# Will this change to a Trainium2 kernel pass its check?

The kernel runs 3 model parts in a row (qformer, siglip, santa) on the 8 cores of one Trainium2 chip. It is written with Tile and Bass and kept as a source tree under src/, which a build step joins into one file. The check builds it, runs it in the instruction-level simulator with the race detector on, and compares the outputs with a reference. The source before the change passes.

## The change

~~~diff
--- a/src/common/attend.py
+++ b/src/common/attend.py
@@ -72,16 +72,16 @@
             ins = chain(nc, o[rows, cols], [(value(t), pT[:, u, t, :]) for t in range(tiles)])
         a = pe.did(ins)
         freed.append(finish(u, o, r, (inverse, a)))
-    n = len(units)
-    for step in range(n + 2):
+    n, lead = len(units), 1 if len(rings.rows) == 2 else 2
+    for step in range(n + lead + 1):
         if step < n:
             maxima(step)
         if fill:
             fill.pop(0)(s)
-        if 0 <= step - 1 < n:
-            weights(step - 1)
-        if 0 <= step - 2:
-            weigh(step - 2)
+        if 0 <= step - lead < n:
+            weights(step - lead)
+        if 0 <= step - lead - 1:
+            weigh(step - lead - 1)
     return freed[-1]
 class Scratch:
     def __init__(self, put):
--- a/src/common/ffn.py
+++ b/src/common/ffn.py
@@ -1,35 +1,37 @@
 from concourse import mybir
+from src.common.halves import spans
 from src.common.matmul import chain
 ACT = mybir.ActivationFunctionType
-def up(k, s, w, x, nb, blocks, bias, hid, banks):
+def up(k, s, w, x, blocks, bias, hid, banks):
     nc, pe, act = k.nc, s.pe, s.act
+    ps = [k.arena.bank(banks[m])[0:n, 0:256] for m, n in enumerate(blocks)]
     marks = []
-    for m, n in enumerate(blocks):
-        ps = k.arena.bank(banks[m % len(banks)])[0:n, 0:256]
-        if m >= len(banks):
-            pe.wait(marks[m - len(banks)])
-        a = pe.did(chain(nc, ps, [(w[:, j, 128 * m : 128 * m + n], x(j)) for j in range(nb)]))
-        act.wait(a)
-        marks.append(act.did(nc.scalar.activation(hid[0:n, m, :], ps, ACT.Gelu_apprx_tanh, bias=bias(m))))
+    for part, (lo, hi) in enumerate(spans(x.cuts)):
+        for m, n in enumerate(blocks):
+            ins = chain(nc, ps[m], [(w[:, j, 128 * m : 128 * m + n], x.block(j)) for j in range(lo, hi)], start=not part, stop=bool(part))
+            if part:
+                a = pe.did(ins)
+                act.wait(a)
+                marks.append(act.did(nc.scalar.activation(hid[0:n, m, :], ps[m], ACT.Gelu_apprx_tanh, bias=bias(m))))
+    s.hand(hid, marks[-1])
     return marks
-def down(k, s, w, hid, ready, nb, blocks, give, banks):
+def down(k, s, w, hid, ready, y, i, blocks, banks):
     nc, pe = k.nc, s.pe
-    out = give[:].rearrange("p s (j t) -> p j s t", t=32)
+    lo, hi = spans(y.cuts)[i]
+    out = y.give[i][:].rearrange("p s (j t) -> p j s t", t=32)
     marks = []
-    for i, j in enumerate(range(0, nb, 2)):
-        n = min(2, nb - j)
-        ps = k.arena.bank(banks[i % len(banks)])[:, 0 : 256 * n]
-        if i >= len(banks):
-            pe.wait(marks[i - len(banks)])
+    for turn, j in enumerate(range(lo, hi, 2)):
+        n = min(2, hi - j)
+        ps = k.arena.bank(banks[turn])[:, 0 : 256 * n]
         for e in range(n):
             for m, rows in enumerate(blocks):
-                if i == 0 and e == 0:
+                if ready and not turn and not e:
                     pe.wait(ready[m])
                 at = 128 * (j + e)
                 ins = nc.tensor.matmul(ps[:, 256 * e : 256 * e + 256], lhsT=w[0:rows, m, at : at + 128], rhs=hid[0:rows, m, :], start=m == 0, stop=m == len(blocks) - 1)
         a = pe.did(ins)
-        line, copy = (s.dve, nc.vector.tensor_copy) if i % 2 else (s.act, nc.scalar.copy)
+        line, copy = (s.dve, nc.vector.tensor_copy) if (turn + i) % 2 else (s.act, nc.scalar.copy)
         line.wait(a)
-        marks.append(line.did(copy(out[:, j : j + n, :, :], ps.rearrange("p (j s t) -> p j s t", j=n, t=32))))
-    return marks
+        marks.append(line.did(copy(out[:, j - lo : j - lo + n, :, :], ps.rearrange("p (j s t) -> p j s t", j=n, t=32))))
+    s.hand(y.give[i], *marks)
 
--- /dev/null
+++ b/src/common/halves.py
@@ -0,0 +1,36 @@
+from src.common.arena import BF
+def spans(cuts):
+    return list(zip(cuts, cuts[1:]))
+class Gathered:
+    def __init__(self, put, name, cuts, width, give=None):
+        self.name, self.cuts, self.width = name, cuts, width
+        self.give = give or [put(f"{name}_give{i}", [128, hi - lo, width], BF) for i, (lo, hi) in enumerate(spans(cuts))]
+        self.all = [put(f"{name}_all{i}", [128, 8, (hi - lo) * width], BF) for i, (lo, hi) in enumerate(spans(cuts))]
+    def names(self):
+        return [f"{self.name}_{i}" for i in range(2)]
+    def part(self, j):
+        return int(j >= self.cuts[1])
+    def block(self, j):
+        i = self.part(j)
+        return self.all[i][:].rearrange("p c (j t) -> p c j t", t=self.width)[:, :, j - self.cuts[i], :]
+    def own(self, j):
+        i = self.part(j)
+        return self.give[i][:, j - self.cuts[i], :]
+    def send(self, k):
+        for n, got, given in zip(self.names(), self.all, self.give):
+            k.x.gather(n, got[:], given[:].rearrange("p j t -> p (j t)"))
+class Scattered:
+    def __init__(self, put, name, cuts):
+        self.name, self.cuts = name, cuts
+        self.give, self.got = ([put(f"{name}_{n}{i}", [128, 8, 32 * (hi - lo)], BF) for i, (lo, hi) in enumerate(spans(cuts))] for n in ("give", "got"))
+    def names(self):
+        return [f"{self.name}_{i}" for i in range(2)]
+    def send(self, k, i):
+        k.x.scatter(self.names()[i], self.got[i][:], self.give[i][:])
+    def fold(self, k, s, bank):
+        ps = k.arena.bank(bank)[:, 0 : 32 * self.cuts[-1]]
+        for (lo, hi), got in zip(spans(self.cuts), self.got):
+            for c in range(8):
+                ins = k.nc.tensor.matmul(ps[:, 32 * lo : 32 * hi], lhsT=k.consts.ident[:], rhs=got[:, c, :], start=c == 0, stop=c == 7)
+        return ps.rearrange("p (j t) -> p j t", t=32), s.pe.did(ins)
+
--- a/src/common/matmul.py
+++ b/src/common/matmul.py
@@ -3,8 +3,4 @@
     for i, (lhsT, rhs) in enumerate(pairs):
         ins = nc.tensor.matmul(out, lhsT=lhsT, rhs=rhs, start=start and i == 0, stop=stop and i == last)
     return ins
-def blocks_of(x_all, width, j):
-    return x_all[:].rearrange("p c (j t) -> p c j t", t=width)[:, :, j, :]
-def fold(nc, ident, ps, got):
-    return chain(nc, ps, [(ident[:], got[:, c, :]) for c in range(8)])
 
--- a/src/common/norm.py
+++ b/src/common/norm.py
@@ -17,7 +17,7 @@
         ins = k.nc.vector.tensor_tensor(out, ps, xb[:], ALU.add)
         return (out, ins) if view is None else ins
     return make
-def layer_norm(k, s, x, ready, own, twice, width, eps, gain, bank, fill=()):
+def layer_norm(k, s, x, ready, own, twice, width, eps, gain, bank, cuts, emit, fill=()):
     nc, norm, ones = k.nc, k.norm, k.consts.ones
     pe, act, dve, pool = s.pe, s.act, s.dve, s.pool
     n = own + twice
@@ -57,5 +57,7 @@
     if fill:
         fill.pop(0)(s)
     dve.wait(a, g)
-    return out, dve.did(nc.vector.tensor_tensor(out, out, over(rstd, n), ALU.mult))
+    for lo, hi in zip(cuts, cuts[1:]):
+        part = out[:, lo:hi, :]
+        emit(lo, hi, part, dve.did(nc.vector.tensor_tensor(part, part, over(rstd, hi - lo), ALU.mult)))
 
--- a/src/qformer/cross_attention.py
+++ b/src/qformer/cross_attention.py
@@ -1,11 +1,11 @@
 from src.common.attend import attend
-from src.common.matmul import blocks_of, chain
+from src.common.matmul import chain
 from src.qformer import heads
 from src.qformer.config import SCALE
 from src.qformer.plan import CROSS
 def queries(k, s, p):
     ps = k.arena.bank(3)[:, 0:256]
-    a = s.pe.did(chain(k.nc, ps, [(p.w_cq[:, j, :], blocks_of(p.x_all[0], 32, j)) for j in range(6)]))
+    a = s.pe.did(chain(k.nc, ps, [(p.w_cq[:, j, :], p.x[0].block(j)) for j in range(6)]))
     heads.queries(k, s, p, ps, a, "q_b_cq", 1)
 def run(k, s, p):
     kT = p.kT[:].rearrange("p r c -> p (r c)")
--- a/src/qformer/layer.py
+++ b/src/qformer/layer.py
@@ -1,7 +1,6 @@
 from concourse import mybir
 from src.common.ffn import down, up
 from src.common.lines import Section
-from src.common.matmul import blocks_of, fold
 from src.common.out_proj import project
 from src.common.warm import warm
 from src.qformer import cross_attention, heads, inputs, memory, residual, self_attention
@@ -24,23 +23,23 @@
         memory.keys_out(k, s, p, 0, memory.keys(k, s, p, 0, range(4)))
         inputs.turn_own(k, s, p, 3, k.stack2.turn(k, s, 4))
     with Section(k, "q_out0") as s:
-        k.norm.meet(s, 1, 0, p.r, p.x_give, p.xb)
+        k.norm.meet(s, 1, 0, p.r, *p.x[0].give, p.xb)
         s.pe.meet(p.w_o, 0, 1, 2)
         ps, a = project(k, s, lambda c: p.w_o[:, c, :], lambda c: p.mix_got[0][:, c, :], 8, 6, 0)
         marks = []
         fill = [lambda s: memory.keys(k, s, p, 1, (0,)), lambda s: memory.keys(k, s, p, 1, (1,)), lambda s: marks.append(memory.keys(k, s, p, 1, (2, 3)))]
         residual.close(k, s, p, ps, (a,), ("q_g_a", "q_b_a", None), fill)
         memory.keys_out(k, s, p, 1, marks[-1])
-    k.x.gather("x0", p.x_all[0][:], p.x_give[:].rearrange("p j t -> p (j t)"))
+    p.x[0].send(k)
     k.x.scatter("k", p.kT[:], p.k_give[:])
 def cross_queries(k, p):
     with Section(k, "q_cross_q") as s:
         s.pe.meet(p.w_cq, 3)
         s.act.wait(heads.mask_bias(k, s, p, "q_b_cq", 1))
         memory.values(k, s, p, 0)
-        cross_attention.queries(k, s, p)
         memory.values(k, s, p, 1)
         s.hand(p.v_give, (s.act, s.act.n))
+        cross_attention.queries(k, s, p)
         s.dve.wait(k.stack3.turn(k, s, 4))
         s.dve.did(k.nc.vector.tensor_tensor(p.xb[:], p.xb[:], k.wide("q_b_co", 32), ALU.add))
     k.x.scatter("v", p.v[:], p.v_give[:])
@@ -53,30 +52,32 @@
     k.x.scatter("mix1", p.mix_got[1][:], p.mix_give[:])
 def second_out(k, p):
     with Section(k, "q_out1") as s:
-        k.norm.meet(s, 1, 0, p.r, p.x_give, p.xb)
+        k.norm.meet(s, 1, 0, p.r, *p.x[0].give, p.xb)
         s.pe.meet(p.w_co, 0, 1, 2)
         ps, a = project(k, s, lambda c: p.w_co[:, c, :], lambda c: p.mix_got[1][:, c, :], 8, 6, 0)
         fill = [lambda s: warm(k, 2), lambda s: warm(k, 3), lambda s: warm(k, 21)]
         residual.close(k, s, p, ps, (a,), ("q_g_c", "q_b_c", "q_b_down"), fill)
         k.nc.scalar.preload_act_table_set("gelu_apprx_tanh_and_others")
-    k.x.gather("x1", p.x_all[1][:], p.x_give[:].rearrange("p j t -> p (j t)"))
+    p.x[1].send(k)
 def ffn(k, p):
     with Section(k, "q_ffn") as s:
         s.pe.meet(p.w_up, p.w_down, *range(7))
-        s.act.meet(p.hid, p.y_give, 0, 1, 2, 3, 5)
-        s.dve.meet(p.y_give, 4, 6)
-        marks = up(k, s, p.w_up, lambda j: blocks_of(p.x_all[1], 32, j), 6, BLOCKS, lambda m: k.col("q_b_up", m), p.hid, (0, 1, 2))
+        s.act.meet(p.hid, *p.y.give, 0, 1, 2, 3)
+        s.dve.meet(*p.y.give, 4, 6)
+        marks = up(k, s, p.w_up, p.x[1], BLOCKS, lambda m: k.col("q_b_up", m), p.hid, (0, 1, 2))
         k.stack4.turn(k, s, 6)
-        marks = down(k, s, p.w_down, p.hid, marks, 6, BLOCKS, p.y_give, (3, 4, 5))
-        s.hand(p.y_give, *marks)
+        down(k, s, p.w_down, p.hid, marks, p.y, 0, BLOCKS, (3, 4))
+    p.y.send(k, 0)
+    with Section(k, "q_down") as s:
+        down(k, s, p.w_down, p.hid, [], p.y, 1, BLOCKS, (5,))
         k.nc.scalar.preload_act_table_set("natural_log_exp_and_others")
         warm(k, 16)
-    k.x.scatter("y", p.y_got[:], p.y_give[:])
+    p.y.send(k, 1)
 def close(k, s, p):
     k.norm.meet(s, 1, 0, 3, 4, p.r, p.xb, p.y0T)
     s.act.meet(4)
     s.pe.meet(*range(5))
-    ps = k.arena.bank(0)[:, 0:192]
-    a = s.pe.did(fold(k.nc, k.consts.ident, ps, p.y_got))
-    return residual.close(k, s, p, ps.rearrange("p (j t) -> p j t", t=32), (a,), ("q_g_m", "q_b_m", None), [lambda s: warm(k, 2), lambda s: warm(k, 3), lambda s: warm(k, 4)], end=True)
+    ps, a = p.y.fold(k, s, 0)
+    fill = [lambda s: warm(k, 2), lambda s: warm(k, 3), lambda s: warm(k, 4)]
+    return residual.close(k, s, p, ps, (a,), ("q_g_m", "q_b_m", None), fill, end=True)
 
--- a/src/qformer/plan.py
+++ b/src/qformer/plan.py
@@ -1,8 +1,10 @@
 from src.common.arena import BF, F32
 from src.common.attend import Rings
+from src.common.halves import Gathered, Scattered
 SELF = Rings(rows=(0, 1), shifted=(2, 3), sums=(5,), outputs=(4,))
-CROSS = Rings(rows=(0, 1), shifted=(2, 3), sums=(5,), outputs=(4, 6))
+CROSS = Rings(rows=(0, 1, 7), shifted=(2, 3), sums=(5,), outputs=(4, 6))
 MEMORY = (6, 5)
+CUTS = (0, 3, 6)
 class Plan:
     def __init__(self, m):
         p = m.early.put
@@ -33,11 +35,10 @@
         self.mix_got = [p(f"mix_got{n}", [128, 8, 32], BF) for n in (0, 1)]
         self.xb = p("xb", [128, 6, 32], F32)
         self.r = p("r", [128, 6, 32], F32)
-        self.x_give = p("x_give", [128, 6, 32], BF)
-        self.x_all = [p(f"x_all{n}", [128, 8, 6 * 32], BF) for n in (0, 1)]
+        x0 = Gathered(p, "x0", CUTS, 32)
+        self.x = [x0, Gathered(p, "x1", CUTS, 32, x0.give)]
         self.hid = p("hid", [128, 3, 256], BF)
-        self.y_give = p("y_give", [128, 8, 6 * 32], BF)
-        self.y_got = p("y_got", [128, 8, 6 * 32], BF)
+        self.y = Scattered(p, "y", (0, 4, 6))
     def shared(self):
-        return [self.kT, self.v, *self.mix_got, *self.x_all, self.y_got]
+        return [self.kT, self.v, *self.mix_got, *self.x[0].all, *self.x[1].all, *self.y.got]
 
--- a/src/qformer/residual.py
+++ b/src/qformer/residual.py
@@ -1,18 +1,24 @@
 from concourse import mybir
 from src.common.norm import layer_norm, total
+from src.qformer.plan import CUTS
 ALU = mybir.AluOpType
 def close(k, s, p, ps, ready, names, fill=(), end=False):
     nc, dve, wide = k.nc, s.dve, k.wide
     gain, bias, following = names
-    out, mark = layer_norm(k, s, total(k, ps, p.xb, p.r), ready, 6, 0, 32, 1e-5, lambda lo, hi: wide(gain, 32, lo, hi), 1, fill)
-    dve.wait(mark)
+    x = p.x[0]
+    def emit(lo, hi, part, mark):
+        dve.wait(mark)
+        if end:
+            return dve.did(nc.vector.tensor_tensor(p.y0T[:], part, wide(bias, 32), ALU.add))
+        give = x.give[x.part(lo)]
+        s.hand(give, dve.did(nc.vector.tensor_tensor(give[:], part, wide(bias, 32, lo, hi), ALU.add)))
+    cuts = (0, 6) if end else CUTS
+    layer_norm(k, s, total(k, ps, p.xb, p.r), ready, 6, 0, 32, 1e-5, lambda lo, hi: wide(gain, 32, lo, hi), 1, cuts, emit, fill)
     if end:
-        return dve.did(nc.vector.tensor_tensor(p.y0T[:], out, wide(bias, 32), ALU.add))
-    a = dve.did(nc.vector.tensor_tensor(p.x_give[:], out, wide(bias, 32), ALU.add))
-    s.hand(p.x_give, a)
+        return dve, dve.n
+    out = k.norm.out[:, 0:192].rearrange("p (j t) -> p j t", t=32)
     dve.did(nc.vector.tensor_tensor(p.xb[:], out, wide(bias, 32), ALU.add))
     if following:
         dve.settle()
         dve.did(nc.vector.tensor_tensor(p.xb[:], p.xb[:], wide(following, 32), ALU.add))
-    return a
 
--- a/src/santa/plan.py
+++ b/src/santa/plan.py
@@ -1,4 +1,6 @@
 from src.common.arena import BF, F32
+from src.common.halves import Gathered
+CUTS = (0, 8, 16)
 class Plan:
     def __init__(self, m):
         p = m.early.again().put
@@ -11,7 +13,7 @@
         p = m.last.put
         self.kT = p("t_kT", [128, 12, 321], BF)
         self.res_give, self.res_got = p("t_res_give", [128, 16 * 12], BF), p("t_res_got", [128, 8, 24], BF)
-        self.h_give, self.h_all = p("t_h_give", [128, 16, 12], BF), p("t_h_all", [128, 8, 192], BF)
+        self.h = Gathered(p, "t_h", CUTS, 12)
         self.q_give, self.q_got = p("t_q_give", [128, 8, 24], BF), p("t_q_got", [128, 16, 24], BF)
         self.v_new = p("t_v_new", [12, 128], BF)
         self.pT = p("t_pT", [81, 4, 192], BF)
@@ -20,5 +22,5 @@
         self.mix_give, self.mix_all = p("t_mix_give", [128, 192], BF), p("t_mix_all", [128, 8, 192], BF)
         self.y, self.y_all = p("t_y", [96, 256], BF), p("t_y_all", [96, 8, 256], BF)
     def shared(self):
-        return [self.res_got, self.h_all, self.q_got, self.mix_all, self.y_all]
+        return [self.res_got, *self.h.all, self.q_got, self.mix_all, self.y_all]
 
--- a/src/santa/projections.py
+++ b/src/santa/projections.py
@@ -1,15 +1,15 @@
 from concourse import mybir
-from src.common.matmul import blocks_of, chain
+from src.common.matmul import chain
 ALU = mybir.AluOpType
 ACT = mybir.ActivationFunctionType
 def new_token(k, s, p, dma):
     nc, pe = k.nc, s.pe
     ps = k.arena.bank(2)[:, 0:12]
-    a = pe.did(chain(nc, ps, [(p.w_k[:, j, :], p.h_give[:, j, :]) for j in range(16)]))
+    a = pe.did(chain(nc, ps, [(p.w_k[:, j, :], p.h.own(j)) for j in range(16)]))
     s.dve.wait(a)
     s.dve.did(nc.vector.tensor_scalar(p.kT[:, :, 320], ps, k.col("t_b_k"), None, ALU.add))
     ps = k.arena.bank(3)[0:12, 0:128]
-    chain(nc, ps, [(p.h_give[:, j, :], p.w_v[:, j, :]) for j in range(16)], stop=False)
+    chain(nc, ps, [(p.h.own(j), p.w_v[:, j, :]) for j in range(16)], stop=False)
     a = pe.did(nc.tensor.matmul(ps, lhsT=k.consts.ones[0:1, 0:12], rhs=p.rows[:, 0:128], start=False, stop=True))
     s.act.wait(a)
     a = s.act.did(nc.scalar.copy(p.v_new[:], ps))
@@ -21,7 +21,7 @@
     marks = []
     for h in range(2):
         ps = k.arena.bank(4 + h)[:, 0:96]
-        a = s.pe.did(chain(nc, ps, [(p.w_q[j // 8][:, j % 8, 128 * h : 128 * h + 128], blocks_of(p.h_all, 12, j)) for j in range(16)]))
+        a = s.pe.did(chain(nc, ps, [(p.w_q[j // 8][:, j % 8, 128 * h : 128 * h + 128], p.h.block(j)) for j in range(16)]))
         out, src = p.q_give[:, :, 12 * h : 12 * h + 12], ps.rearrange("p (c b) -> p c b", b=12)
         bias = k.col("t_b_q", h)
         if h:
--- a/src/santa/residual.py
+++ b/src/santa/residual.py
@@ -1,13 +1,16 @@
 from concourse import mybir
 from src.common.norm import layer_norm
+from src.santa.plan import CUTS
 ALU = mybir.AluOpType
 def enter(k, s, p, y1T, tokens):
     nc, wide = k.nc, k.wide
     first = tokens(0, 12)
-    out, a = layer_norm(k, s, y1T[:, :, 0:12], [first], 9, 7, 12, 1e-5, lambda lo, hi: wide("t_g_a", 12, lo, hi), 1, [lambda s: tokens(12, 32)])
-    s.dve.wait(a)
-    a = s.dve.did(nc.vector.tensor_tensor(p.h_give[:], out, wide("t_b_a", 12), ALU.add))
-    s.hand(p.h_give, a)
+    def emit(lo, hi, part, mark):
+        s.dve.wait(mark)
+        give = p.h.give[p.h.part(lo)]
+        s.hand(give, s.dve.did(nc.vector.tensor_tensor(give[:], part, wide("t_b_a", 12, lo, hi), ALU.add)))
+    fill = [lambda s: tokens(12, 32)]
+    layer_norm(k, s, y1T[:, :, 0:12], [first], 9, 7, 12, 1e-5, lambda lo, hi: wide("t_g_a", 12, lo, hi), 1, CUTS, emit, fill)
     s.pool.wait(first)
     give = p.res_give[:].rearrange("p (s b i) -> p i s b", b=12, i=2)
     for i, to, src in ((0, slice(0, 5), slice(0, 9, 2)), (0, slice(5, 8), slice(1, 6, 2)), (1, slice(0, 4), slice(1, 8, 2)), (1, slice(4, 8), slice(0, 7, 2))):
--- a/src/schedule.py
+++ b/src/schedule.py
@@ -21,7 +21,6 @@
 from src.siglip import residual as siglip_residual
 from src.siglip.pack import pack
 from src.siglip.plan import Plan as SiglipPlan
-NAMES = ("k", "v", "mix0", "x0", "mix1", "x1", "y", "y0", "s_x0", "s_mix", "s_x1", "s_y", "y1", "t_res", "t_h", "t_q", "t_mix", "t_y")
 class Memory:
     def __init__(self, a):
         self.kept = a.region("kept", 25 * 1024)
@@ -54,22 +53,24 @@
     with Section(k, "q_end") as sec:
         a = qformer.close(k, sec, p)
         siglip_residual.enter(k, sec, s, p.y0T, a)
-    k.x.gather("s_x0", s.x_all[0][:], siglip.flat(s.x_give))
+    s.x[0].send(k)
     natural(k, "y0_rows", p.y0T, p.y0, 6, (3,))
-    k.x.gather_rows("y0", k.y0_all[:, :], p.y0[:], behind=s.x_all[0])
+    k.x.gather_rows("y0", k.y0_all[:, :], p.y0[:], behind=s.x[0].all[1])
 def last(k, s, t):
     with Section(k, "s_end") as sec:
         santa_residual.enter(k, sec, t, s.y1T, siglip.close(k, sec, s))
-    k.x.gather("t_h", t.h_all[:], siglip.flat(t.h_give))
+    t.h.send(k)
     k.x.scatter("t_res", t.res_got[:], t.res_give[:].rearrange("p (s f) -> p s f", s=8))
     natural(k, "y1_rows", s.y1T, s.y1, 9, (4, 5))
-    k.x.gather_rows("y1", k.y1_all[:, :], s.y1[:], behind=t.h_all)
+    k.x.gather_rows("y1", k.y1_all[:, :], s.y1[:], behind=t.h.all[1])
 def run(tc, ins, outs):
     k = State(tc, ins, outs)
     m, st = k.memory, k.stream
     p, s, t = QformerPlan(m), SiglipPlan(m), SantaPlan(m)
     with tc.manual_schedule():
-        k.x = Exchanges(k, NAMES, [*p.shared(), *s.shared(), *t.shared(), k.y0_all, k.y1_all])
+        halves = [*p.x, p.y, *s.x, s.y, t.h]
+        names = ["k", "v", "mix0", "mix1", "y0", "s_mix", "y1", "t_res", "t_q", "t_mix", "t_y", *[n for h in halves for n in h.names()]]
+        k.x = Exchanges(k, names, [*p.shared(), *s.shared(), *t.shared(), k.y0_all, k.y1_all])
         setup(k, p)
         qformer_load.first(k, p, st)
         qformer.self_half(k, p)
@@ -88,27 +89,27 @@
         st.after(p.mix_got[1])
         qformer_load.ffn_weights(k, p, st)
         qformer.second_out(k, p)
-        st.after(p.x_all[1])
+        st.after(p.x[1].all[1])
         siglip_load.loads(k, s, st)
         qformer.ffn(k, p)
         pack(k, s)
-        st.after(p.y_got)
+        st.after(p.y.got[1])
         siglip_load.out_weights(k, s, st, slice(0, 4))
         between(k, p, s)
-        st.after(s.x_all[0])
+        st.after(s.x[0].all[1])
         siglip_load.out_weights(k, s, st, slice(4, 8))
         siglip_load.up_weights(k, s, st)
         siglip.attention(k, s)
         st.after(s.mix_got)
         siglip_load.down_weights(k, s, st)
         siglip.out(k, s)
-        st.after(s.x_all[1])
+        st.after(s.x[1].all[1])
         for name, tensor in (("k_past", t.k_nat), ("v_past", t.v_nat)):
             santa_load.cache(k, name, tensor, st)
         santa_load.loads(k, t, st, ("w_k", "w_v"))
         siglip.ffn(k, s)
         santa.turn_keys(k, t)
-        st.after(s.y_got)
+        st.after(s.y.got[1])
         santa_load.split(k, t, st, "w_q", t.w_q)
         last(k, s, t)
         store(k, k.outs[0], k.y0_all)
--- a/src/siglip/attention.py
+++ b/src/siglip/attention.py
@@ -1,24 +1,27 @@
 from concourse import mybir
 from src.common.arena import BF
 from src.common.attend import attend
-from src.common.matmul import blocks_of, chain
+from src.common.halves import spans
+from src.common.matmul import chain
 from src.siglip.config import SCALE
 from src.siglip.plan import ATTEND
 ALU = mybir.AluOpType
 ACT = mybir.ActivationFunctionType
 def project(k, s, p):
-    nc, pe = k.nc, s.pe
-    marks = []
-    for i, bank in enumerate((4, 5, 6, 3)):
-        ps = k.arena.bank(bank)[0:108, 0:256]
-        a = pe.did(chain(nc, ps, [(p.w_qkv[:, j, i, :], blocks_of(p.x_all[0], 32, j)) for j in range(9)]))
-        bias = k.col("s_pack", i, parts=108)
-        if i % 2:
-            s.act.wait(a)
-            marks.append(s.act.did(nc.scalar.activation(p.qk[:, i, :], ps, ACT.Identity, bias=bias)))
-        else:
-            s.dve.wait(a)
-            marks.append(s.dve.did(nc.vector.tensor_scalar(p.qk[:, i, :], ps, bias, None, ALU.add)))
+    nc, pe, x = k.nc, s.pe, p.x[0]
+    ps, marks = [k.arena.bank(bank)[0:108, 0:256] for bank in (4, 5, 6, 3)], []
+    for part, (lo, hi) in enumerate(spans(x.cuts)):
+        for i in range(4):
+            ins = chain(nc, ps[i], [(p.w_qkv[:, j, i, :], x.block(j)) for j in range(lo, hi)], start=not part, stop=bool(part))
+            if not part:
+                continue
+            a, bias = pe.did(ins), k.col("s_pack", i, parts=108)
+            if i % 2:
+                s.act.wait(a)
+                marks.append(s.act.did(nc.scalar.activation(p.qk[:, i, :], ps[i], ACT.Identity, bias=bias)))
+            else:
+                s.dve.wait(a)
+                marks.append(s.dve.did(nc.vector.tensor_scalar(p.qk[:, i, :], ps[i], bias, None, ALU.add)))
     return marks
 def turn_values(k, s, p, ready):
     ps = k.arena.bank(4, BF)[:, 0:352].rearrange("p (t i c) -> p t i c", t=2, c=44)
--- a/src/siglip/layer.py
+++ b/src/siglip/layer.py
@@ -1,7 +1,6 @@
 from concourse import mybir
 from src.common.ffn import down, up
 from src.common.lines import Section
-from src.common.matmul import blocks_of, fold
 from src.common.out_proj import project
 from src.common.warm import warm
 from src.siglip import attention as heads
@@ -9,8 +8,6 @@
 from src.siglip.config import FF_BLOCKS
 from src.siglip.plan import ATTEND
 ALU = mybir.AluOpType
-def flat(t):
-    return t[:].rearrange("p j t -> p (j t)")
 def attention(k, p):
     with Section(k, "s_attention") as s:
         k.attn.meet(s, ATTEND, p.mix_give, p.ext_give, p.qk)
@@ -21,31 +18,31 @@
     k.x.scatter_heads("s_mix", p.mix_got, p.mix_give, p.ext_give)
 def out(k, p):
     with Section(k, "s_out") as s:
-        k.norm.meet(s, 1, 0, p.r, p.x_give, p.xb)
+        k.norm.meet(s, 1, 0, p.r, *p.x[0].give, p.xb)
         s.pe.meet(*p.w_o, 0, 1, 2)
         ps, a = project(k, s, lambda c: p.w_o[c // 4][:, c % 4, :] if c < 8 else p.w_o[1][:, 4, :], lambda c: p.mix_got[:, c, :], 9, 9, 0)
         residual.middle(k, s, p, ps, a)
         k.nc.scalar.preload_act_table_set("gelu_apprx_tanh_and_others")
-    k.x.gather("s_x1", p.x_all[1][:], flat(p.x_give))
+    p.x[1].send(k)
 def bias(k, m):
     return k.col("s_b_up", m) if m < 4 else k.col("s_b_up4", parts=26)
 def ffn(k, p):
     with Section(k, "s_ffn") as s:
         s.pe.meet(p.w_up, p.w_down, *range(7))
-        s.act.meet(p.hid, p.y_give, 0, 1, 2, 3, 5)
-        s.dve.meet(p.y_give, 4, 6)
-        marks = up(k, s, p.w_up, lambda j: blocks_of(p.x_all[1], 32, j), 9, FF_BLOCKS, lambda m: bias(k, m), p.hid, (0, 1, 2))
-        marks = down(k, s, p.w_down, p.hid, marks, 9, FF_BLOCKS, p.y_give, (3, 4, 5, 6))
-        s.hand(p.y_give, *marks)
+        s.act.meet(p.hid, *p.y.give, *range(5), 5)
+        s.dve.meet(*p.y.give, 6)
+        marks = up(k, s, p.w_up, p.x[1], FF_BLOCKS, lambda m: bias(k, m), p.hid, range(5))
+        down(k, s, p.w_down, p.hid, marks, p.y, 0, FF_BLOCKS, (5, 6, 0))
+    p.y.send(k, 0)
+    with Section(k, "s_down") as s:
+        down(k, s, p.w_down, p.hid, [], p.y, 1, FF_BLOCKS, (1, 2))
         k.nc.scalar.preload_act_table_set("natural_log_exp_and_others")
-        warm(k, 16)
-    k.x.scatter("s_y", p.y_got[:], p.y_give[:])
+        warm(k, 12)
+    p.y.send(k, 1)
 def close(k, s, p):
     k.norm.meet(s, 1, 0, p.y1T, p.xb)
     s.pe.meet(0, 1, 2)
-    ps = k.arena.bank(0)[:, 0:288]
-    a = s.pe.did(fold(k.nc, k.consts.ident, ps, p.y_got))
-    ps = ps.rearrange("p (j t) -> p j t", t=32)
+    ps, a = p.y.fold(k, s, 0)
     def tokens(lo, hi):
         s.dve.wait(a)
         return s.dve.did(k.nc.vector.tensor_tensor(p.y1T[:, :, lo:hi], ps[:, :, lo:hi], p.xb[:, :, lo:hi], ALU.add))
--- a/src/siglip/plan.py
+++ b/src/siglip/plan.py
@@ -1,6 +1,8 @@
 from src.common.arena import BF, F32
 from src.common.attend import Rings
-ATTEND = Rings(rows=(0, 1), shifted=(2, 3), sums=(5,), outputs=(6, 4))
+from src.common.halves import Gathered, Scattered
+CUTS = (0, 5, 9)
+ATTEND = Rings(rows=(0, 1, 7), shifted=(2, 3), sums=(5,), outputs=(6, 4))
 class Plan:
     def __init__(self, m):
         p = m.siglip.put
@@ -15,17 +17,16 @@
         self.y1T = p("s_y1T", [128, 9, 32], BF)
         self.y1 = p("s_y1", [32, 1152], BF)
         p = m.work.again().put
-        self.x_all = [p(f"s_x_all{n}", [128, 8, 9 * 32], BF) for n in (0, 1)]
+        x0 = Gathered(p, "s_x0", CUTS, 32)
+        self.x = [x0, Gathered(p, "s_x1", CUTS, 32, x0.give)]
         self.mix_got = p("s_mix_got", [128, 9, 32], BF)
-        self.y_got = p("s_y_got", [128, 8, 9 * 32], BF)
         self.qk = p("s_qk", [108, 4, 256], BF)
         self.v = p("s_v", [128, 2, 144], BF)
         self.mix_give, self.ext_give = p("s_mix_give", [128, 8, 32], BF), p("s_ext_give", [40, 8, 32], BF)
         self.r = p("s_r", [128, 9, 32], F32)
         self.xb = p("s_xb", [128, 9, 32], F32)
-        self.x_give = p("s_x_give", [128, 9, 32], BF)
         self.hid = p("s_hid", [128, 5, 256], BF)
-        self.y_give = p("s_y_give", [128, 8, 9 * 32], BF)
+        self.y = Scattered(p, "s_y", (0, 6, 9))
     def shared(self):
-        return [*self.x_all, self.mix_got, self.y_got]
+        return [*self.x[0].all, *self.x[1].all, self.mix_got, *self.y.got]
 
--- a/src/siglip/residual.py
+++ b/src/siglip/residual.py
@@ -1,20 +1,23 @@
 from concourse import mybir
 from src.common.norm import layer_norm, total
 from src.common.warm import warm
+from src.siglip.plan import CUTS
 ALU = mybir.AluOpType
+def emit(k, s, p, bias):
+    def run(lo, hi, part, mark):
+        s.dve.wait(mark)
+        give = p.x[0].give[p.x[0].part(lo)]
+        s.hand(give, s.dve.did(k.nc.vector.tensor_tensor(give[:], part, k.wide(bias, 32, lo, hi), ALU.add)))
+    return run
 def enter(k, s, p, y0T, ready):
     nc, wide = k.nc, k.wide
-    out, a = layer_norm(k, s, y0T[:], [ready], 6, 3, 32, 1e-6, lambda lo, hi: wide("s_g_a", 32, lo, hi), 2)
-    s.dve.wait(a)
-    a = s.dve.did(nc.vector.tensor_tensor(p.x_give[:], out, wide("s_b_a", 32), ALU.add))
-    s.hand(p.x_give, a)
+    fill = [lambda s: None, lambda s: warm(k, 3), lambda s: warm(k, 12)]
+    layer_norm(k, s, y0T[:], [ready], 6, 3, 32, 1e-6, lambda lo, hi: wide("s_g_a", 32, lo, hi), 3, CUTS, emit(k, s, p, "s_b_a"), fill)
     for lo, hi in ((0, 6), (6, 9)):
         s.dve.did(nc.vector.tensor_tensor(p.xb[:, lo:hi, :], y0T[:, 0 : hi - lo, :], wide("s_b_o", 32, lo, hi), ALU.add))
 def middle(k, s, p, ps, ready):
     nc, wide = k.nc, k.wide
-    out, a = layer_norm(k, s, total(k, ps, p.xb, p.r), [ready], 9, 0, 32, 1e-6, lambda lo, hi: wide("s_g_m", 32, lo, hi), 1, [lambda s: warm(k, 2), lambda s: warm(k, 3), lambda s: warm(k, 3)])
-    s.dve.wait(a)
-    a = s.dve.did(nc.vector.tensor_tensor(p.x_give[:], out, wide("s_b_m", 32), ALU.add))
-    s.hand(p.x_give, a)
+    fill = [lambda s: warm(k, 2), lambda s: warm(k, 3), lambda s: warm(k, 21)]
+    layer_norm(k, s, total(k, ps, p.xb, p.r), [ready], 9, 0, 32, 1e-6, lambda lo, hi: wide("s_g_m", 32, lo, hi), 1, CUTS, emit(k, s, p, "s_b_m"), fill)
     s.dve.did(nc.vector.tensor_tensor(p.xb[:], p.r[:], wide("s_b_down", 32), ALU.add))
 
~~~

## Review

The diff changes the step lead in attend.py and adds bank 7 to the rows of two Rings. This read, from that first hunk, asks how Rings, the row banks and the waits between maxima, weights and weigh are set, and whether a lead of 2 with three row banks keeps each bank's reader ahead of its next writer.

~~~text
$ cat -n src/common/attend.py | sed -n '1,80p'
1	from concourse import mybir
2	from src.common.arena import BF, F32
3	from src.common.matmul import chain
4	ALU = mybir.AluOpType
5	ACT = mybir.ActivationFunctionType
6	class Rings:
7	    def __init__(self, rows, shifted, sums, outputs):
8	        self.rows, self.shifted, self.sums, self.outputs = rows, shifted, sums, outputs
9	    def banks(self):
10	        return [*self.rows, *self.shifted, *self.sums, *self.outputs]
11	def attend(k, s, units, tiles, values, scale, rings, scratch, finish, fill=()):
12	    nc, ones, ident = k.nc, k.consts.ones, k.consts.ident
13	    pe, act, dve = s.pe, s.act, s.dve
14	    diag, pT, maxes, recip = scratch
15	    pieces = -(-tiles // 4)
16	    each = tiles // pieces
17	    groups, value_marks = values
18	    fill, read, turned, exped, freed, summed = list(fill), [], [], [], [], []
19	    def maxima(u):
20	        q, keys, ready = units[u]
21	        pe.wait(*ready)
22	        for c in range(pieces):
23	            i = u * pieces + c
24	            if i >= len(rings.rows):
25	                pe.wait(read[i - len(rings.rows)])
26	            ps = k.arena.bank(rings.rows[i % len(rings.rows)])[:, 0 : 128 * each]
27	            a = pe.did(nc.tensor.matmul(ps, lhsT=q, rhs=keys[:, 128 * each * c : 128 * each * (c + 1)], start=True, stop=True))
28	            dve.wait(a)
29	            read.append(dve.did(nc.vector.tensor_reduce(maxes[:, 2 * u + c : 2 * u + c + 1], ps, mybir.AxisListType.X, ALU.max)))
30	        top, a = maxes[:, 2 * u : 2 * u + 1], read[-1]
31	        if pieces == 2:
32	            dve.wait(a)
33	            a = dve.did(nc.vector.tensor_tensor(top, top, maxes[:, 2 * u + 1 : 2 * u + 2], ALU.max))
34	        dve.wait(a)
35	        turned.append(dve.did(nc.vector.tensor_scalar(diag[:, u, :], ident[:], top, -1.0, ALU.mult, ALU.mult)))
36	    def weights(u):
37	        q, keys, _ = units[u]
38	        pe.wait(turned[u])
39	        for c in range(pieces):
40	            i = u * pieces + c
41	            if i >= len(rings.shifted):
42	                pe.wait(exped[i - len(rings.shifted)])
43	            ps = k.arena.bank(rings.shifted[i % len(rings.shifted)])[:, 0 : 128 * each]
44	            shift = diag[:, u, :].unsqueeze(1).broadcast_to([128, each, 128])
45	            nc.tensor.matmul(ps, lhsT=ones[:], rhs=shift, start=True, stop=False)
46	            for t in range(each):
47	                at = 128 * (each * c + t)
48	                ins = nc.tensor.matmul(ps[:, 128 * t : 128 * t + 128], lhsT=keys[:, at : at + 128], rhs=q, start=False, stop=t == each - 1)
49	            a = pe.did(ins)
50	            act.wait(a)
51	            exped.append(act.did(nc.scalar.activation(pT[:, u, each * c : each * (c + 1), :], ps, ACT.Exp, scale=scale)))
52	    def weigh(u):
53	        if u >= len(rings.sums):
54	            pe.wait(summed[u - len(rings.sums)])
55	        if u >= len(rings.outputs):
56	            pe.wait(freed[u - len(rings.outputs)])
57	        total = k.arena.bank(rings.sums[u % len(rings.sums)])[:, 0:128]
58	        for c in range(pieces):
59	            pe.wait(exped[u * pieces + c])
60	            pairs = [(ones[:], pT[:, u, t, :]) for t in range(each * c, each * (c + 1))]
61	            ins = chain(nc, total, pairs, start=c == 0, stop=c == pieces - 1)
62	        a = pe.did(ins)
63	        r = recip[:, 128 * (u % 4) : 128 * (u % 4) + 128]
64	        act.wait(a)
65	        a = act.did(nc.scalar.activation(r, total, ACT.Ln))
66	        summed.append(a)
67	        act.wait(a)
68	        inverse = act.did(nc.scalar.activation(r, r, ACT.Exp, scale=-1.0))
69	        pe.wait(*value_marks)
70	        o = k.arena.bank(rings.outputs[u % len(rings.outputs)])
71	        for rows, cols, value in groups(u):
72	            ins = chain(nc, o[rows, cols], [(value(t), pT[:, u, t, :]) for t in range(tiles)])
73	        a = pe.did(ins)
74	        freed.append(finish(u, o, r, (inverse, a)))
75	    n = len(units)
76	    for step in range(n + 2):
77	        if step < n:
78	            maxima(step)
79	        if fill:
80	            fill.pop(0)(s)
~~~

Attend.py lines 24-26 wait on the read mark one ring back, so a bank's next row waits for the DVE read of its last one; banks() at line 9 sets no wait. Still open: bank 7 as a third row. This grep, from the Rings hunks, asks which lines of src name a PSUM bank, a meet or a hand, and whether any other writer uses bank 7.

~~~text
$ grep -rnE 'bank\(|\bbanks|\.meet\(|\.hand\(|, 7\b|PSUM|psum' src
src/common/turn.py:5:    ps = k.arena.bank(bank, BF)[:, 0 : n * rows].rearrange("p (j r) -> p j r", r=rows)
src/common/turn.py:12:    ps = k.arena.bank(bank, BF)[0:cols, 0 : 128 * n]
src/common/norm.py:11:        s.dve.meet(self.near, self.cen, self.sq, self.out, self.rstd, bank, *more)
src/common/norm.py:12:        s.act.meet(self.rstd, bank + 1)
src/common/norm.py:13:        s.pool.meet(self.out, self.cen)
src/common/norm.py:27:    mean, var = (k.arena.bank(b)[:, 0:width] for b in (bank, bank + 1))
src/common/warm.py:7:        k.nc.tensor.matmul(k.arena.bank(BANK), lhsT=k.consts.ones[:], rhs=k.warm.source[:], start=True, stop=True)
src/common/arena.py:12:        self.psum = [nc.alloc_psum_tensor(f"bank{i}", [128, 512], F32) for i in range(8)]
src/common/arena.py:13:        self.tensors = {t.name: t for t in self.psum}
src/common/arena.py:28:    def bank(self, i, dtype=F32):
src/common/arena.py:29:        ap = self.psum[i][:]
src/common/rows_out.py:3:def natural(k, name, srcT, nat, n, banks):
src/common/rows_out.py:7:            ps, ins = turn_back(k, [srcT[:, b + j, :] for j in range(m)], banks[i], 32)
src/common/lines.py:3:    def __init__(self, engine, sem, psum):
src/common/lines.py:4:        self.engine, self.sem, self.psum, self.n = engine, sem, psum, 0
src/common/lines.py:13:        tensors = [self.psum[t] if isinstance(t, int) else t for t in tensors]
src/common/lines.py:21:        nc, psum = k.nc, k.arena.psum
src/common/lines.py:23:        self.pe, self.act, self.dve, self.pool = (Line(e, k.sems[n], psum) for n, e in engines.items())
src/common/lines.py:26:        tensor = self.k.arena.psum[tensor] if isinstance(tensor, int) else tensor
src/common/setup.py:14:        s.hand(c.ones, a)
src/common/setup.py:15:        s.hand(k.warm.source, b)
src/common/vectors.py:19:        ps = k.arena.bank(bank, BF)[:, 0 : self.rows]
src/common/ffn.py:4:def up(k, s, w, x, nb, blocks, bias, hid, banks):
src/common/ffn.py:8:        ps = k.arena.bank(banks[m % len(banks)])[0:n, 0:256]
src/common/ffn.py:9:        if m >= len(banks):
src/common/ffn.py:10:            pe.wait(marks[m - len(banks)])
src/common/ffn.py:15:def down(k, s, w, hid, ready, nb, blocks, give, banks):
src/common/ffn.py:21:        ps = k.arena.bank(banks[i % len(banks)])[:, 0 : 256 * n]
src/common/ffn.py:22:        if i >= len(banks):
src/common/ffn.py:23:            pe.wait(marks[i - len(banks)])
src/common/out_proj.py:5:    ps = k.arena.bank(bank)[:, 0 : nb * 32].rearrange("p (j t) -> p j t", t=32)
src/common/attend.py:9:    def banks(self):
src/common/attend.py:26:            ps = k.arena.bank(rings.rows[i % len(rings.rows)])[:, 0 : 128 * each]
src/common/attend.py:43:            ps = k.arena.bank(rings.shifted[i % len(rings.shifted)])[:, 0 : 128 * each]
src/common/attend.py:57:        total = k.arena.bank(rings.sums[u % len(rings.sums)])[:, 0:128]
src/common/attend.py:70:        o = k.arena.bank(rings.outputs[u % len(rings.outputs)])
src/common/attend.py:92:        s.dve.meet(self.diag, self.maxes, self.recip, *rings.rows, *rings.outputs, *more)
src/common/attend.py:93:        s.act.meet(self.pT, self.recip, *rings.shifted, *rings.sums)
src/qformer/self_attention.py:11:    kps, qps = a.bank(3)[:, 0:256], a.bank(4)[:, 0:256]
src/qformer/self_attention.py:12:    vps = a.bank(5)[:, 0:256].rearrange("p (t c) -> p t c", c=128)
(108 lines in all)
~~~

The grep showed 40 of 108 lines, so the list of bank users is incomplete; common/warm.py line 7 writes a named BANK and common/lines.py lines 13 and 26 handle meets and hands. Following lines.py, since every new Section and hand in the diff rests on it: what do wait, meet, hand, did and Section do, and what joins at a Section's end?

~~~text
$ cat -n src/common/lines.py | sed -n '1,60p'
1	import re
2	class Line:
3	    def __init__(self, engine, sem, psum):
4	        self.engine, self.sem, self.psum, self.n = engine, sem, psum, 0
5	    def did(self, ins):
6	        ins.then_inc(self.sem, 1)
7	        self.n += 1
8	        return self, self.n
9	    def wait(self, *marks):
10	        for line, n in marks:
11	            self.engine.wait_ge(line.sem, n)
12	    def meet(self, *tensors):
13	        tensors = [self.psum[t] if isinstance(t, int) else t for t in tensors]
14	        self.engine.clobber_nop([self.engine.lower_ap(t[:]) for t in tensors])
15	    def settle(self):
16	        if self.n:
17	            self.engine.wait_ge(self.sem, self.n)
18	class Section:
19	    def __init__(self, k, name):
20	        self.k, self.name, self.done, self.handed = k, name, {}, set()
21	        nc, psum = k.nc, k.arena.psum
22	        engines = {"pe": nc.tensor, "act": nc.scalar, "dve": nc.vector, "pool": nc.gpsimd}
23	        self.pe, self.act, self.dve, self.pool = (Line(e, k.sems[n], psum) for n, e in engines.items())
24	        self.lines = self.pe, self.act, self.dve, self.pool
25	    def hand(self, tensor, *marks):
26	        tensor = self.k.arena.psum[tensor] if isinstance(tensor, int) else tensor
27	        for line, n in marks:
28	            self.done.setdefault((line.sem, n), []).append(tensor[:])
29	        self.handed.add(tensor.name)
30	    def counted(self, sem, total, *tensors):
31	        self.done[(sem, total)] = [t[:] for t in tensors]
32	        self.handed.update(t.name for t in tensors)
33	    def __enter__(self):
34	        self.guard = self.k.tc.tile_critical(name=self.name, done=self.done)
35	        self.guard.__enter__()
36	        return self
37	    def __exit__(self, kind, value, trace):
38	        if kind is None:
39	            tensors = self.k.arena.tensors
40	            for line in self.lines:
41	                if not line.n:
42	                    continue
43	                body = " ".join(str(i) for i in self.k.nc.cur_bb.bb.instructions if str(i.engine) == str(line.engine.engine))
44	                named = dict.fromkeys(re.findall(r"sym_ap\(([^)]*)\)", body))
45	                rest = [tensors[n][:] for n in named if n in tensors and n not in self.handed]
46	                self.done.setdefault((line.sem, line.n), []).extend(rest)
47	        return self.guard.__exit__(kind, value, trace)
~~~

The grep of bank users printed common/warm.py line 7, which writes k.arena.bank(BANK) by a PE matmul; the number BANK was not printed. This read of the file asks which bank that is, and whether a warm call takes a Section, a wait or a mark that would order it against the new third row bank 7.

~~~text
$ cat -n src/common/warm.py | sed -n '1,20p'
1	BANK = 7
2	class Warm:
3	    def __init__(self, put, dtype):
4	        self.source = put("warm", [128, 512], dtype)
5	def warm(k, n):
6	    for _ in range(n):
7	        k.nc.tensor.matmul(k.arena.bank(BANK), lhsT=k.consts.ones[:], rhs=k.warm.source[:], start=True, stop=True)
~~~

Warm.py line 1 sets BANK to 7, and lines 6-7 give the warm matmuls no did and no wait, so bank 7 now has at least two kinds of PE writer; lines.py line 46 marks remaining tensors at a line's last count. This grep asks where src calls warm, and what fills and ring scratches are passed to attend.

~~~text
$ grep -rnE 'warm\(|attend\(|attn\.meet|fill|Rings\(|units = |tile_critical|clobber_nop' src
src/common/norm.py:20:def layer_norm(k, s, x, ready, own, twice, width, eps, gain, bank, fill=()):
src/common/norm.py:28:    fill, near = list(fill), x
src/common/norm.py:37:    if fill:
src/common/norm.py:38:        fill.pop(0)(s)
src/common/norm.py:49:    if fill:
src/common/norm.py:50:        fill.pop(0)(s)
src/common/norm.py:57:    if fill:
src/common/norm.py:58:        fill.pop(0)(s)
src/common/warm.py:5:def warm(k, n):
src/common/lines.py:14:        self.engine.clobber_nop([self.engine.lower_ap(t[:]) for t in tensors])
src/common/lines.py:34:        self.guard = self.k.tc.tile_critical(name=self.name, done=self.done)
src/common/stream.py:17:        with self.k.tc.tile_critical(name=f"load{self.turn}", done={(sem, 16 * len(pieces)): tensors}):
src/common/setup.py:31:        c.fill(k, s)
src/common/consts.py:15:    def fill(self, k, s):
src/common/attend.py:11:def attend(k, s, units, tiles, values, scale, rings, scratch, finish, fill=()):
src/common/attend.py:18:    fill, read, turned, exped, freed, summed = list(fill), [], [], [], [], []
src/common/attend.py:79:        if fill:
src/common/attend.py:80:            fill.pop(0)(s)
src/qformer/self_attention.py:17:    units = heads.queries(k, s, p, qps, m, "q_b_q", 0)
src/qformer/self_attention.py:29:    units = [(p.qz[:, u, :], p.kT_self[:], [keys, *units[u]]) for u in range(3)]
src/qformer/self_attention.py:32:    fill = [nothing, lambda s: values(1), nothing, beside]
src/qformer/self_attention.py:33:    a = attend(k, s, units, 2, (groups, made), SCALE, SELF, k.attn.views(3, 2), heads.finish(k, s, p), fill)
src/qformer/layer.py:13:        warm(k, 5)
src/qformer/layer.py:31:        fill = [lambda s: memory.keys(k, s, p, 1, (0,)), lambda s: memory.keys(k, s, p, 1, (1,)), lambda s: marks.append(memory.keys(k, s, p, 1, (2, 3)))]
src/qformer/layer.py:32:        residual.close(k, s, p, ps, (a,), ("q_g_a", "q_b_a", None), fill)
src/qformer/layer.py:49:        k.attn.meet(s, CROSS, p.mix_give)
src/qformer/layer.py:52:        warm(k, 12)
src/qformer/layer.py:59:        fill = [lambda s: warm(k, 2), lambda s: warm(k, 3), lambda s: warm(k, 21)]
src/qformer/layer.py:60:        residual.close(k, s, p, ps, (a,), ("q_g_c", "q_b_c", "q_b_down"), fill)
src/qformer/layer.py:73:        warm(k, 16)
src/qformer/layer.py:81:    return residual.close(k, s, p, ps.rearrange("p (j t) -> p j t", t=32), (a,), ("q_g_m", "q_b_m", None), [lambda s: warm(k, 2), lambda s: warm(k, 3), lambda s: warm(k, 4)], end=True)
src/qformer/plan.py:3:SELF = Rings(rows=(0, 1), shifted=(2, 3), sums=(5,), outputs=(4,))
src/qformer/plan.py:4:CROSS = Rings(rows=(0, 1), shifted=(2, 3), sums=(5,), outputs=(4, 6))
src/qformer/cross_attention.py:12:    units = [(p.qz[:, u, :], kT, []) for u in range(3)]
src/qformer/cross_attention.py:13:    a = attend(k, s, units, 8, (heads.whole(lambda t: p.v[:, t, :]), []), SCALE, CROSS, k.attn.views(3, 8), heads.finish(k, s, p))
src/qformer/residual.py:4:def close(k, s, p, ps, ready, names, fill=(), end=False):
src/qformer/residual.py:7:    out, mark = layer_norm(k, s, total(k, ps, p.xb, p.r), ready, 6, 0, 32, 1e-5, lambda lo, hi: wide(gain, 32, lo, hi), 1, fill)
src/santa/layer.py:20:        warm(k, 8)
src/santa/layer.py:28:        warm(k, 14)
src/siglip/layer.py:16:        k.attn.meet(s, ATTEND, p.mix_give, p.ext_give, p.qk)
(47 lines in all)
~~~

The grep printed 40 of 47 lines: qformer/layer.py calls warm at lines 13, 52, 59, 73 and 81 and meets CROSS at line 49; no warm call of siglip is among the lines printed. Hazards to weigh: bank 7 shared, q_down without meets, more exchange names, moved work tiles, the earlier v_give hand. This read asks where warm(k, 12) stands against the cross attention.

~~~text
$ cat -n src/qformer/layer.py | sed -n '34,76p'
34	    k.x.gather("x0", p.x_all[0][:], p.x_give[:].rearrange("p j t -> p (j t)"))
35	    k.x.scatter("k", p.kT[:], p.k_give[:])
36	def cross_queries(k, p):
37	    with Section(k, "q_cross_q") as s:
38	        s.pe.meet(p.w_cq, 3)
39	        s.act.wait(heads.mask_bias(k, s, p, "q_b_cq", 1))
40	        memory.values(k, s, p, 0)
41	        cross_attention.queries(k, s, p)
42	        memory.values(k, s, p, 1)
43	        s.hand(p.v_give, (s.act, s.act.n))
44	        s.dve.wait(k.stack3.turn(k, s, 4))
45	        s.dve.did(k.nc.vector.tensor_tensor(p.xb[:], p.xb[:], k.wide("q_b_co", 32), ALU.add))
46	    k.x.scatter("v", p.v[:], p.v_give[:])
47	def cross_half(k, p):
48	    with Section(k, "q_cross") as s:
49	        k.attn.meet(s, CROSS, p.mix_give)
50	        s.pe.meet(p.kT, *CROSS.banks())
51	        cross_attention.run(k, s, p)
52	        warm(k, 12)
53	    k.x.scatter("mix1", p.mix_got[1][:], p.mix_give[:])
54	def second_out(k, p):
55	    with Section(k, "q_out1") as s:
56	        k.norm.meet(s, 1, 0, p.r, p.x_give, p.xb)
57	        s.pe.meet(p.w_co, 0, 1, 2)
58	        ps, a = project(k, s, lambda c: p.w_co[:, c, :], lambda c: p.mix_got[1][:, c, :], 8, 6, 0)
59	        fill = [lambda s: warm(k, 2), lambda s: warm(k, 3), lambda s: warm(k, 21)]
60	        residual.close(k, s, p, ps, (a,), ("q_g_c", "q_b_c", "q_b_down"), fill)
61	        k.nc.scalar.preload_act_table_set("gelu_apprx_tanh_and_others")
62	    k.x.gather("x1", p.x_all[1][:], p.x_give[:].rearrange("p j t -> p (j t)"))
63	def ffn(k, p):
64	    with Section(k, "q_ffn") as s:
65	        s.pe.meet(p.w_up, p.w_down, *range(7))
66	        s.act.meet(p.hid, p.y_give, 0, 1, 2, 3, 5)
67	        s.dve.meet(p.y_give, 4, 6)
68	        marks = up(k, s, p.w_up, lambda j: blocks_of(p.x_all[1], 32, j), 6, BLOCKS, lambda m: k.col("q_b_up", m), p.hid, (0, 1, 2))
69	        k.stack4.turn(k, s, 6)
70	        marks = down(k, s, p.w_down, p.hid, marks, 6, BLOCKS, p.y_give, (3, 4, 5))
71	        s.hand(p.y_give, *marks)
72	        k.nc.scalar.preload_act_table_set("natural_log_exp_and_others")
73	        warm(k, 16)
74	    k.x.scatter("y", p.y_got[:], p.y_give[:])
75	def close(k, s, p):
76	    k.norm.meet(s, 1, 0, 3, 4, p.r, p.xb, p.y0T)
~~~

Line 52's warm(k, 12) stands after cross_attention.run at line 51, on PE behind weights(2), whose wait on turned[2] (attend.py 38) follows the DVE reads of the last row (lines 29-35); that bank-7 overwrite is ordered. Next hazard: 25 exchange names for 18. This grep, from schedule.py's Exchanges, asks how each name's semaphores are set.

~~~text
$ grep -rnE '.*' src/common/exchange.py
1:ALL = [list(range(8))]
2:class Exchanges:
3:    def __init__(self, k, names, shared):
4:        self.k = k
5:        self.manager = k.tc.collective(replica_groups=ALL, shared_outs=[t[:] for t in shared], sems=len(names))
6:        self.c = self.manager.__enter__()
7:        self.sem = dict(zip(names, self.c.sems))
8:    def _send(self, name, got, given, **pattern):
9:        inc = self.c.remote_dma_broadcast_einops(got, given, remote_sem=self.sem[name], **pattern)
10:        self.c.wait_inc(self.sem[name], inc, acquire=[got])
11:    def scatter_heads(self, name, got, given, rest):
12:        inc = self.c.remote_dma_broadcast_einops(got[:, 0:8, :], given[:], remote_sem=self.sem[name], rearrange="R p S f -> S p R f")
13:        for h in range(2):
14:            out, src = got[64 * h : 64 * h + 64, 8, :], rest[32 * h : 32 * h + 8, :, :]
15:            inc += self.c.remote_dma_broadcast_einops(out, src, remote_sem=self.sem[name], rearrange="R p S f -> S (R p) f")
16:        self.c.wait_inc(self.sem[name], inc, acquire=[got[:]])
17:    def gather(self, name, got, given):
18:        self._send(name, got, given, repeat="R p f -> S p R f")
19:    def gather_rows(self, name, got, given, behind):
20:        gpsimd = self.k.nc.gpsimd
21:        gpsimd.keepalive_nop([gpsimd.lower_ap(behind[:])])
22:        self._send(name, got, given, repeat="R p f -> S (R p) f")
23:    def scatter(self, name, got, given):
24:        self._send(name, got, given, rearrange="R p S f -> S p R f")
25:    def close(self):
26:        self.manager.__exit__(None, None, None)
~~~

Exchange.py lines 5-7 give each name its own semaphore, and lines 9-10 pass that one and acquire=[got] to wait_inc, so halves share no count. Open: moved tiles in m.work.again(). This grep, from the siglip/plan.py hunk, asks which regions exist, their sizes, what again() rewinds, and which tiles are put in work before siglip's.

~~~text
$ grep -rnE 'region|again|\.put\b|\bput\(|def put|self\.(at|size|top|base|used|start|end|lo|hi|free|room|limit)\b|alloc_sbuf|m\.work' src
src/schedule.py:27:        self.kept = a.region("kept", 25 * 1024)
src/schedule.py:28:        self.early = a.region("early", 42752)
src/schedule.py:29:        self.outs = a.region("outs", 24576)
src/schedule.py:30:        self.siglip = a.region("siglip", 29120)
src/schedule.py:31:        self.siglip_out = a.region("siglip_out", 20736)
src/schedule.py:32:        self.work = a.region("work", 62 * 1024)
src/schedule.py:33:        self.last = self.work.again(36 * 1024)
src/schedule.py:39:        put = m.kept.put
src/common/norm.py:8:        self.cen, self.out, self.sq = put("n_cen", [128, 288], F32), put("n_out", [128, 288], F32), put("n_sq", [128, 288], BF)
src/common/norm.py:9:        self.near, self.rstd = put("n_near", [128, 288], BF), put("n_rstd", [128, 32], F32)
src/common/warm.py:4:        self.source = put("warm", [128, 512], dtype)
src/common/arena.py:9:        self.base = (nc.sbuf_base + 31) // 32 * 32
src/common/arena.py:10:        self.slab = nc.alloc_sbuf_tensor("slab", [128, SLAB], mybir.dt.uint8)
src/common/arena.py:11:        self.top = 0
src/common/arena.py:20:        t = self.nc.alloc_sbuf_tensor_at(name, list(shape), dtype, offset=self.base + offset)
src/common/arena.py:23:    def region(self, name, size):
src/common/arena.py:24:        r = Region(self, name, self.top, size)
src/common/arena.py:25:        self.top += size
src/common/arena.py:26:        assert self.top <= SLAB, f"{name} ends at {self.top}"
src/common/arena.py:33:        self.arena, self.name, self.start, self.size, self.top = arena, name, start, size, start
src/common/arena.py:34:    def put(self, name, shape, dtype):
src/common/arena.py:35:        t, self.top = self.arena.at(name, shape, dtype, self.top)
src/common/arena.py:36:        assert self.top <= self.start + self.size, f"{name} ends at {self.top - self.start} of {self.size} in {self.name}"
src/common/arena.py:38:    def again(self, offset=0):
src/common/arena.py:39:        return Region(self.arena, self.name, self.start + offset, self.size - offset)
src/common/consts.py:6:        self.id32, self.ident = put("id32", [128, 128], F32), put("ident", [128, 128], BF)
src/common/consts.py:7:        self.ones = put("ones", [128, 128], BF)
src/common/consts.py:8:        self.epses = put("epses", [128, 2], F32)
src/common/vectors.py:5:        self.rows, self.used, self.at, self.parts = rows, 0, {}, []
src/common/vectors.py:6:        self.raw = put(name + "_raw", [rows, 128], dtype)
src/common/vectors.py:7:        self.cols = put(name + "_cols", [128, rows], F32)
src/common/vectors.py:9:        if name not in self.at:
src/common/vectors.py:11:            self.at[name] = (self.used, n)
src/common/vectors.py:12:            self.used += n
src/common/vectors.py:14:        r0 = self.at[name][0] + first
src/common/vectors.py:15:        assert self.used <= self.rows, name
src/common/attend.py:88:        self.diag, self.pT = put("a_diag", [128, 4, 128], BF), put("a_pT", [128, 24, 128], BF)
src/common/attend.py:89:        self.maxes, self.recip = put("a_maxes", [128, 8], F32), put("a_recip", [128, 512], F32)
src/qformer/plan.py:8:        p = m.early.put
src/qformer/plan.py:13:        p = m.outs.put
(51 lines in all)
~~~

Schedule.py lines 32-33 make work 62 KiB and last begin 36 KiB inside it; arena.py line 39 rewinds without a mark of its own. Siglip's s_x0 halves now lie behind the give tiles, so their bytes move. From the plan.py hunk: which qformer tiles lie at those work offsets, and might another core's s_x0 land on one still in use?

~~~text
$ cat -n src/qformer/plan.py | sed -n '5,43p'
5	MEMORY = (6, 5)
6	class Plan:
7	    def __init__(self, m):
8	        p = m.early.put
9	        self.x_nat = [p("x_nat0", [96, 768], BF), p("x_nat1", [80, 768], BF), p("x_nat2", [80, 768], BF)]
10	        self.x_own = p("x_own", [32, 768], BF)
11	        self.mem_nat = p("mem_nat", [128, 1408], BF)
12	        self.w_ck, self.w_cv = ([p(f"{n}{half}", [128, 11, 384], BF) for half in (0, 1)] for n in ("w_ck", "w_cv"))
13	        p = m.outs.put
14	        self.w_o, self.w_co = (p(n, [128, 8, 768], BF) for n in ("w_o", "w_co"))
15	        p = m.kept.put
16	        self.y0T = p("y0T", [128, 6, 32], BF)
17	        self.y0 = p("y0", [32, 768], BF)
18	        p = m.work.put
19	        self.w_q, self.w_k, self.w_v, self.w_cq = (p(n, [128, 6, 128], BF) for n in ("w_q", "w_k", "w_v", "w_cq"))
20	        self.w_up = p("w_up", [128, 6, 384], BF)
21	        self.w_down = p("w_down", [128, 3, 768], BF)
22	        self.xT = p("xT", [128, 6, 256], BF)
23	        self.memT = p("memT", [128, 11, 128], BF)
24	        self.row_v, self.rows = p("q_row_v", [1, 128], BF), p("q_rows", [1, 768 * 2], BF)
25	        self.masked_bias = p("masked_bias", [128, 2], F32)
26	        self.qz = p("qz", [128, 3, 128], BF)
27	        self.kT = p("kT", [128, 8, 128], BF)
28	        self.v = p("v", [128, 8, 128], BF)
29	        self.kT_self = p("kT_self", [128, 256], BF)
30	        self.v_self = p("v_self", [128, 2, 128], BF)
31	        self.k_give, self.v_give = p("k_give", [128, 8, 128], BF), p("v_give", [128, 8, 128], BF)
32	        self.mix_give = p("mix_give", [128, 8, 32], BF)
33	        self.mix_got = [p(f"mix_got{n}", [128, 8, 32], BF) for n in (0, 1)]
34	        self.xb = p("xb", [128, 6, 32], F32)
35	        self.r = p("r", [128, 6, 32], F32)
36	        self.x_give = p("x_give", [128, 6, 32], BF)
37	        self.x_all = [p(f"x_all{n}", [128, 8, 6 * 32], BF) for n in (0, 1)]
38	        self.hid = p("hid", [128, 3, 256], BF)
39	        self.y_give = p("y_give", [128, 8, 6 * 32], BF)
40	        self.y_got = p("y_got", [128, 8, 6 * 32], BF)
41	    def shared(self):
42	        return [self.kT, self.v, *self.mix_got, *self.x_all, self.y_got]
~~~

Qformer plan lines 18-19: w_q, w_k, w_v and w_cq (6*128*2 = 1536 bytes each) fill work 0-6144, where s_x0's halves land (576-5184); their readers precede the y sends every core awaits, so likely closed. Open: meets of bank 7 by the vector engine against trailing warms. This grep asks where clobber_nop, tile_critical and collective are defined.

~~~text
$ grep -rnE 'clobber_nop|def tile_critical|def collective|tile_critical\(|keepalive_nop' lib/concourse
(library or docs, not printed)
~~~

The grep pointed to lib/concourse/tile_rust.pyi line 849 for tile_critical and tile.py line 2266 for collective, with clobber_nop a stub. The new q_down and s_down sections restart Line counts at 0 on the same semaphores. This read asks how a section takes its entry waits, and what happens to the counts.

~~~text
$ cat -n lib/concourse/tile_rust.pyi | sed -n '849,926p'
(library or docs, not printed)
~~~

Those stub lines give the signature of tile_critical, with done at line 854, and no body; entry waits and counts stay open, as does the collective's limit on semaphores. From the cross_queries hunk, v_give is now handed at act's count before queries. This look at memory.py asks which engines write v_give, and whether that count covers both halves without queries behind them.

~~~text
$ grep -rnE '.*' src/qformer/memory.py
1:from src.common.matmul import chain
2:from src.common.turn import turn_blocks
3:from src.common.warm import BANK
4:from src.qformer.plan import MEMORY
5:def starts(c):
6:    return c // 2 * 192 + c % 2 * 64
7:def turn(k, s, p):
8:    for bank, (lo, hi) in ((MEMORY[0], (0, 8)), (BANK, (8, 11))):
9:        ps, ins = turn_blocks(k, [p.mem_nat[:, 128 * j : 128 * j + 128] for j in range(lo, hi)], bank, 128)
10:        a = s.pe.did(ins)
11:        s.dve.wait(a)
12:        s.dve.did(k.nc.vector.tensor_copy(p.memT[:, lo:hi, :], ps))
13:def keys(k, s, p, b, tiles):
14:    nc, ps = k.nc, k.arena.bank(MEMORY[b])
15:    for t in tiles:
16:        at, here = starts(4 * b + t), ps[:, 128 * t : 128 * t + 128]
17:        w, col = p.w_ck[at // 384], at % 384
18:        chain(nc, here, [(w[:, j, col : col + 128], p.memT[:, j, :]) for j in range(11)], stop=False)
19:        ins = nc.tensor.matmul(here, lhsT=p.rows[:, at : 128 + at], rhs=k.consts.ones[0:1, :], start=False, stop=True)
20:    return s.pe.did(ins)
21:def keys_out(k, s, p, b, ready):
22:    s.act.wait(ready)
23:    ps = k.arena.bank(MEMORY[b])
24:    a = s.act.did(k.nc.scalar.copy(p.k_give[:, 4 * b : 4 * b + 4, :], ps.rearrange("p (s r) -> p s r", r=128)))
25:    s.hand(MEMORY[b], a)
26:def values(k, s, p, b):
27:    nc = k.nc
28:    ps = k.arena.bank(MEMORY[b])[:, 0:384]
29:    chain(nc, ps, [(p.memT[:, j, :], p.w_cv[b][:, j, :]) for j in range(11)], stop=False)
30:    a = s.pe.did(nc.tensor.matmul(ps, lhsT=k.consts.ones[0:1, :], rhs=p.rows[:, 768 + 384 * b : 1152 + 384 * b], start=False, stop=True))
31:    give = p.v_give[:].rearrange("p (j e) c -> p j e c", e=2)
32:    s.act.wait(a)
33:    for e in range(2):
34:        s.act.did(nc.scalar.copy(give[:, 2 * b : 2 * b + 2, e, :], ps.rearrange("p (j c) -> p j c", c=192)[:, :, 64 * e : 64 * e + 128]))
~~~

Memory.py lines 32-34 show values writing v_give by act copies alone, in order, so act's count after both halves covers it and queries adds nothing. Left open: section entry waits and counts, the collective's semaphore limit, and the unread attend scratch and norm lines. Does the changed kernel pass the check with these unread points weighed?

## Verdict

1. The change splits the x, s_x and t_h gathers and the y and s_y scatters in two parts, adds q_down and s_down, and in CROSS and ATTEND makes bank 7 a third row, with a lead of 2.
2. Bank 7 is also BANK of warm.py line 1, written by warm without marks. Warm(k, 12) at qformer/layer.py:52 follows the attend on PE; weights(2) waits turned[2] (attend.py:38), behind the DVE reads at lines 29-35. Row reuse waits on read (24-26). Earlier warms precede the rows on PE. This risk weighs most and closes.
3. Exchange.py:5-10 gives each half its own semaphore and acquire, so no half counts for another.
4. Work bytes: s_x0's halves fall at 576-5184, over w_q to w_cq (qformer/plan.py:19, four of 1536). A core sends s_x0 after y from every core, behind those reads. Siglip's tiles stay below last at 36 KiB.
5. v_give: memory.py:32-34 writes it by act alone; act's count before queries covers both halves.
6. Down's second part starts behind PE's waits on every ready mark in the first; siglip's banks 1 and 2 hold nothing still unread, as up's activations were waited, and qformer's bank 5 is among neither up's banks nor the first part's.
7. Siglip's norm in q_end uses banks 3 and 4, which layer.py:76 and the act and PE meets in the hunk already claim.
8. Open: how a section carries counts across q_ffn and q_down, the collective's limit for 25 semaphores, the unread norm body. They likely hold, since sections already share semaphores.

Forecast: passes.

## The check

~~~text
tile_stack_qformer_siglip_santa.py: 43 modules, 1440 lines
Relative error of output 0 in the simulator: 3.465e-03
Relative error of output 1 in the simulator: 4.517e-03
Relative error of output 2 in the simulator: 5.242e-03
1 passed
~~~

## What the pass rests on

The changed kernel passed with relative errors of at most 5.242e-03, so the row order held in that run. In the cross attention PE returns to a row bank before weights(0), so the row wait carries that reuse. Does taking away the wait of attend.py lines 24-25 make a run fail, and with which message?

With three row banks, the wait at attend.py lines 24-25 holds the PE matmul of row i until the DVE reduce of row i - 3 has read the same bank. In the cross attention each of three units makes two rows (8 tiles, two pieces). With a lead of 2, row 3 returns to bank 0 in maxima(1), before weights(0) waits on turned[0]. Without the row wait, no wait in attend orders that matmul behind the reduce of row 0, so the race detector should report the PE write against the DVE read.

~~~diff
--- a/src/common/attend.py
+++ b/src/common/attend.py
@@ -21,8 +21,6 @@
         pe.wait(*ready)
         for c in range(pieces):
             i = u * pieces + c
-            if i >= len(rings.rows):
-                pe.wait(read[i - len(rings.rows)])
             ps = k.arena.bank(rings.rows[i % len(rings.rows)])[:, 0 : 128 * each]
             a = pe.did(nc.tensor.matmul(ps, lhsT=q, rhs=keys[:, 128 * each * c : 128 * each * (c + 1)], start=True, stop=True))
             dve.wait(a)
~~~

Likely a data race: a RaceCondition on bank0 in q_cross, between the PE matmul of row 3 at the maxima matmul and the DVE tensor_reduce of row 0, since the self attention keeps its order through turned[0].

~~~text
tile_stack_qformer_siglip_santa.py: 43 modules, 1438 lines
E   concourse.bass_interp.WorkerRaceCondition: Worker process crashed during simulation: 2 (exit code 1), 4 (exit code 1), 5 (exit code 1), 8 (exit code 1)
E   Worker 2 raised bass_rust.PsumBankConflict: PSUM bank conflict (core 1): DVE READ(bank0) and the earlier PE WRITE(bank0) both use PSUM bank 0, partitions 0-31, and nothing orders them: the earlier instruction is PE instruction #283 and engine DVE is only synchronized with PE instructions through #280. Two engines may not access one 2048-byte PSUM bank within the same 32-partition quadrant at the same time, reads included and whether or not their bytes overlap (here partitions 0-127 on PE and 0-127 on DVE): the bank is one single-ported RAM per partition and the hardware does not arbitrate. On trn2 the NEFF runs to completion and NRT reports TRAINIUM_NC_ERROR_TYPE_PSUM_COLLISION (NRT_EXEC_COMPLETED_WITH_ERR, code 1004), a colliding read can return corrupted data and a colliding Activation or DVE write is mostly dropped; measured for every pairing of a PE write, an Activation read or write and a DVE read or write in one block, clean across quadrants and across banks. Order the two with a semaphore wait, or put them on different banks. (neuron-cc's scheduler fences such pairs, in a 
E   Prior Instruction I-835 :  PE Matmult out=[dt.float32@bank0_set:[[512, 128], [1, 512]]] in=[dt.bfloat16@timed_kernel/kT_141_set+512:[[1024, 128], [1, 512]], dt.bfloat16@timed_kernel/qz_140_set+128:[[384, 128], [1, 128]]] start_tensor_calc=True stop_tensor_calc=True tile_size=(128, 128) tile_position=(0, 0)  update:S[line_pe]++1 layer=timed_kernel
E   Current Instruction I-824 : DVE TensorReduce wait:S[line_dve]>=36 out=[dt.float32@timed_kernel/a_maxes_105_set:[[8, 128], [1, 1]]] in=[dt.float32@bank0_set:[[512, 128], [1, 512]]] op=AluOpType.max axis=AxisListType.X  update:S[line_dve]++1 layer=timed_kernel
E   Prior WRITE AP: PhysicalAccessPattern(ap=[[512, 128], [1, 512]], offset=0, dtype=dt.float32, dynamic_ap_info=None, memref='bank0', memsetref='bank0_set', shape_register=None, bass_ap=None)
E   Current READ AP: PhysicalAccessPattern(ap=[[512, 128], [1, 512]], offset=0, dtype=dt.float32, dynamic_ap_info=None, memref='bank0', memsetref='bank0_set', shape_register=None, bass_ap=None)
E   Prior Instruction Traceback:
E     File "test_sim_stack_qformer_siglip_santa.py", line 1161, in test_tile_stack_qformer_siglip_santa
E       _rtest()
E     File "test_sim_stack_qformer_siglip_santa.py", line 867, in test_tile_stack_qformer_siglip_santa
E       _ret = tile_stack_qformer_siglip_santa_kernel(tc, ins, outs)
E     File "src/main.py:13, in tile_stack_qformer_siglip_santa_kernel
E       schedule__run(tc, ins, outs)
E     File "src/schedule.py:88, in schedule__run
E       qformer_layer__cross_half(k, p)
E     File "src/qformer/layer.py:50, in qformer_layer__cross_half
E       qformer_cross_attention__run(k, s, p)
E     File "src/qformer/cross_attention.py:13, in qformer_cross_attention__run
E       a = common_attend__attend(k, s, units, 8, (qformer_heads__whole(lambda t: p.v[:, t, :]), []), qformer_config__SCALE, qformer_plan__CROSS, k.attn.views(3, 8), qformer_heads__finish(k, s, p))
E     File "src/common/attend.py:76, in common_attend__attend
E       maxima(step)
E     File "src/common/attend.py:25, in maxima
E       a = pe.did(nc.tensor.matmul(ps, lhsT=q, rhs=keys[:, 128 * each * c : 128 * each * (c + 1)], start=True, stop=True))
E   Current Instruction Traceback:
E     File "test_sim_stack_qformer_siglip_santa.py", line 1161, in test_tile_stack_qformer_siglip_santa
E       _rtest()
E     File "test_sim_stack_qformer_siglip_santa.py", line 867, in test_tile_stack_qformer_siglip_santa
E       _ret = tile_stack_qformer_siglip_santa_kernel(tc, ins, outs)
E     File "src/main.py:13, in tile_stack_qformer_siglip_santa_kernel
E       schedule__run(tc, ins, outs)
E     File "src/schedule.py:88, in schedule__run
E       qformer_layer__cross_half(k, p)
E     File "src/qformer/layer.py:50, in qformer_layer__cross_half
E       qformer_cross_attention__run(k, s, p)
E     File "src/qformer/cross_attention.py:13, in qformer_cross_attention__run
E       a = common_attend__attend(k, s, units, 8, (qformer_heads__whole(lambda t: p.v[:, t, :]), []), qformer_config__SCALE, qformer_plan__CROSS, k.attn.views(3, 8), qformer_heads__finish(k, s, p))
E     File "src/common/attend.py:76, in common_attend__attend
E       maxima(step)
E     File "src/common/attend.py:27, in maxima
E       read.append(dve.did(nc.vector.tensor_reduce(maxes[:, 2 * u + c : 2 * u + c + 1], ps, common_attend__mybir.AxisListType.X, common_attend__ALU.max)))
E   (The other workers' errors are in this exception's `raised`, and on stderr.)
1 failed
~~~

## Why

In src/common/attend.py, maxima makes PE wait, before it writes a row bank again, on the mark of the DVE reduce that read that bank's previous row. The changed kernel passed with this wait. Without it, worker 2 reported PE's write of bank0 and DVE's read of it as unordered in the cross attention: row 3's matmul (qz+128, kT+512) against row 0's reduce. The runs do not isolate bank 7 against warm, the lead of 2, or the split exchanges.

The try forecast this pair under the name RaceCondition; worker 2's message was PsumBankConflict, inside WorkerRaceCondition.

In the cross attention, where PE returns to a row bank before weights(0), the source before the change and the changed kernel passed with the wait on that bank's previous reduce, and the changed kernel failed without it.

Read before the verdict: src/common/attend.py:1-80, src/common/lines.py:1-60, src/common/warm.py:1-20, src/qformer/layer.py:34-76, src/qformer/plan.py:5-43, lib/concourse/tile_rust.pyi:849-926.
